# Will this change to a Trainium2 kernel pass its check?

The kernel runs 4 model parts in a row (moonenc, mixerb, ret350, qwenmoe) on the 8 cores of one Trainium2 chip. It is written with Tile and Bass and kept as a source tree under src/, which a build step joins into one file. The check builds it, runs it in the instruction-level simulator with the race detector on, and compares the outputs with a reference. The source before the change passes.

## The change

~~~diff
--- a/src/common/columns.py
+++ b/src/common/columns.py
@@ -1,7 +1,7 @@
 from concourse import bass
 from src.common.types import BF16, F32
-AT = {"r_a": (0, 8), "r_m": (8, 8), "m_c": (16, 6), "mb_c": (22, 6), "q_a": (28, 16), "q_bq": (44, 2), "q_bk": (46, 2), "own": (48, 1)}
-ROWS = 49
+AT = {"r_a": (0, 8), "r_m": (8, 8), "m_c": (16, 6), "mb_c": (22, 6), "q_a": (28, 16), "own": (44, 1)}
+ROWS = 45
 def plan():
     return [("cols", [128, ROWS], F32)]
 def plan_rows():
@@ -15,10 +15,6 @@
     for name, n in (("r_a", "ret350_g_a"), ("r_m", "ret350_g_m"), ("m_c", "mixerb_g_c0"), ("mb_c", "mixerb_b_c0"), ("q_a", "qwenmoe_g_a")):
         first, count = AT[name]
         engine.dma_start(out=rows[first : first + count, :], in_=ins[n].rearrange("(b p) -> b p", p=128))
-    for name, n in (("q_bq", "qwenmoe_b_q"), ("q_bk", "qwenmoe_b_k")):
-        first, count = AT[name]
-        dst = rows[first : first + count, :].rearrange("two (h d) -> two h d", h=2)
-        engine.dma_start(out=dst, in_=ins[n].rearrange("(h two d) -> two h d", h=2, two=2))
 def load_own(k, engine, rows, src, segments):
     for at, n, first in segments:
         part = src.rearrange("(o n) -> o n", o=1)[:, bass.ds(first + k.pid * n, n)]
--- a/src/common/exchange.py
+++ b/src/common/exchange.py
@@ -1,7 +1,7 @@
 from concourse import mybir
 from concourse.replica_groups import get_cc_xor_peer_info
 from src.common.types import BF16, CORES, GROUPS
-LANES = ["qkv0", "heads0", "qkv1", "heads1", "rows", "chans", "hr", "ms", "po0", "po1", "n", "mix0", "mix1", "y0", "y1", "y2", "res", "y3_0", "y3_1", "credit"]
+LANES = ["qkv0", "heads0", "qkv1", "heads1", "rows", "chans", "hr", "ms", "po0", "po1", "n", "nr", "mix0", "mix1", "y0", "y1", "y2", "res", "y3_0", "y3_1", "credit"]
 def ring_of_rows(nc):
     return [nc.dram_tensor(f"rows{i}", [8, 64 * 1024], BF16)[:, :] for i in range(2)]
 def enter(tc, landing):
--- a/src/qwenmoe/attention.py
+++ b/src/qwenmoe/attention.py
@@ -1,7 +1,7 @@
 from src.common import transposes, warm
 from src.common.types import ACT, ALU, AX
 from src.qwenmoe.config import HEADS, TOKENS
-P_READY = (6, 8, 11, 15)
+P_READY = (10, 12, 15, 19)
 FLIPPED = (5, 6, 7, 9)
 MIXED = (8, 10)
 def emit(k, s, j, t, done):
@@ -9,14 +9,16 @@
     units = [(h, u) for h in range(HEADS) for u in range(2)]
     ps = [a.bank(h, u)[:, 0 : 128 * (u + 1)] for h, u in units]
     flips = [a.bank16(*at)[:, 0 : 128 * (u + 1)].rearrange("p (c q) -> p c q", q=128) for at, (_, u) in zip(((2, 0), (2, 1), (0, 0), (0, 1)), units)]
-    nc.tensor.wait_ge(j.dve, 16)
+    nc.tensor.wait_ge(j.dve, 20)
     for i, (h, u) in enumerate(units):
         scores(nc, k, t, ps[i], h, u).then_inc(s.pe, 1)
         nc.vector.wait_ge(s.pe, i + 1)
         nc.vector.tensor_reduce(t["nm"][:, i : i + 1], ps[i], axis=AX.X, op=ALU.max, negate=True).then_inc(s.dve, 1)
-        nc.scalar.wait_ge(s.dve, i + 1)
-        total = t["qsum"][:, i : i + 1]
-        nc.scalar.activation(p(t, i), ps[i], ACT.Exp, bias=t["nm"][:, i : i + 1], accum_out=total).then_inc(s.act, 1)
+        total, rstd = t["qsum"][:, i : i + 1], t["qrs"][:, u : u + 1]
+        nc.vector.wait_ge(s.dve, 2 * i + 1)
+        nc.vector.tensor_scalar(t["nm"][:, 4 + i : 5 + i], t["nm"][:, i : i + 1], rstd, None, op0=ALU.mult).then_inc(s.dve, 1)
+        nc.scalar.wait_ge(s.dve, 2 * i + 2)
+        nc.scalar.activation(p(t, i), ps[i], ACT.Exp, bias=t["nm"][:, 4 + i : 5 + i], scale=rstd, accum_out=total).then_inc(s.act, 1)
     for i in range(2):
         norm(nc, s, t, i)
     copy(nc, s, t, flips, 0)
@@ -29,16 +31,16 @@
     warm.fill(k, 4, 3)
     for i in range(3):
         flip(nc, k, s, t, flips, i)
-    mix(nc, a, s, t, 0, 13)
+    mix(nc, a, s, t, 0, 17)
     flip(nc, k, s, t, flips, 3)
-    mix(nc, a, s, t, 1, 18)
+    mix(nc, a, s, t, 1, 22)
     for h in range(HEADS):
         nc.scalar.wait_ge(s.pe, MIXED[h])
         nc.scalar.copy(t[f"mix{h}"], a.bank(3, h)[:, 0:TOKENS]).then_inc(s.act, 1)
     done[s.act, 5] = [t["mix0"]]
-    done[s.act, 6] = [t["nm"], t["p"], t["qsum"], t["mix1"], *(x[:] for x in a.pairs)]
+    done[s.act, 6] = [t["nm"], t["qrs"], t["p"], t["qsum"], t["mix1"], *(x[:] for x in a.pairs)]
     done[s.pe, 10] = [*(t[n] for n in ("qq", "qk2", "mask", "p", "p0", "p1", "qv")), k.c["ident"], k.c["zeros"], *(x[:] for x in a.pairs)]
-    done[s.dve, 18] = [*(t[n] for n in ("nm", "qsum", "p", "p0", "p1")), *(x[:] for x in a.pairs)]
+    done[s.dve, 22] = [*(t[n] for n in ("nm", "qrs", "qsum", "p", "p0", "p1")), *(x[:] for x in a.pairs)]
 def p(t, i):
     return t["p"][:, i, 0 : 128 * (i % 2 + 1)]
 def scores(nc, k, t, ps, h, u):
--- a/src/qwenmoe/load.py
+++ b/src/qwenmoe/load.py
@@ -3,6 +3,9 @@
 from src.qwenmoe.config import HEADS, MASK, NB, SCALE
 def small(k, t):
     nc, ins = k.nc, k.ins
+    for j, n in enumerate(("b_q", "b_k")):
+        src = ins["qwenmoe_" + n].rearrange("(o h two d) -> o two h d", o=1, h=HEADS, two=2)
+        nc.sync.dma_start(out=t["b_qk"][:, j].rearrange("o two (h d) -> o two h d", h=HEADS), in_=src)
     nc.sync.dma_start(out=t["b_v"], in_=ins["qwenmoe_b_v"].rearrange("(o n) -> o n", o=1))
     for j, n in enumerate(("cos", "sin")):
         nc.sync.dma_start(out=t["qtrig"][:, j], in_=ins["qwenmoe_" + n].rearrange("(p c) n -> p c n", p=128))
--- a/src/qwenmoe/plan.py
+++ b/src/qwenmoe/plan.py
@@ -3,6 +3,7 @@
 from src.qwenmoe.config import COLS, HEADS, NB, OWN, ROT, TOKENS
 SMALL = [
     ("b_v", [1, COLS], BF16),
+    ("b_qk", [1, 2, 2, 128], BF16),
     ("mask", [128, 128], BF16),
     ("qtrig", [128, 2, 2, ROT], BF16),
     ("qcos", [128, TOKENS], BF16),
@@ -13,8 +14,12 @@
 RAW = [2 * NB, COLS]
 WORK = [
     ("qsq", [128, NB, OWN], BF16),
-    ("qcol", [OWN, 2 + OWN], F32),
-    ("nT", [128, NB, OWN], BF16),
+    ("qcol", [OWN, 4], F32),
+    ("qrow", [1, 2 * OWN], F32),
+    ("rinv", [1, TOKENS], BF16),
+    ("qrs", [128, 2], F32),
+    ("qcos_k", [128, TOKENS], F32),
+    ("qsin_k", [128, TOKENS], F32),
     ("nk", [128, NB, TOKENS], BF16),
     ("hv", [128, 2 * NB, TOKENS], BF16),
     ("qq", [128, 2, TOKENS], BF16),
@@ -51,5 +56,6 @@
     t |= a.pack(arena.LAND - 5120, arena.LAND, [("vtmp", [128, 2, 2, COLS], F32)])
     t |= a.pack(arena.WORK, arena.LAND - 5120, WORK)
     t |= a.pack(arena.LAND, arena.TABLES_RET350, LAND)
+    t |= a.pack(arena.TABLES_RET350, arena.SLOT_A, [("qrow_all", [1, 2, 8, OWN], F32)])
     return t
 
--- a/src/qwenmoe/project.py
+++ b/src/qwenmoe/project.py
@@ -4,44 +4,61 @@
 def emit(k, s, t, done):
     nc, a, gain = k.nc, k.arena, columns.of(k, "q_a")
     src = t["n_all"].rearrange("p r (b t) -> p b r t", b=NB)
+    rstd, inverse = (t["qrow_all"][:, w].rearrange("p r f -> p (r f)") for w in range(2))
     for g in range(4):
         dst = t["nk"][:, 2 * g : 2 * g + 2].rearrange("p b (r t) -> p b r t", t=OWN)
         nc.vector.tensor_copy(dst, src[:, 2 * g : 2 * g + 2]).then_inc(s.dve, 1)
+    nc.vector.tensor_copy(t["rinv"], inverse).then_inc(s.dve, 1)
+    spread = a.bank(0, 0)[:, 0:TOKENS]
+    by_token = a.bank(0, 1)[:, 0:2]
     for j, n in enumerate(("wf_k", "wf_q")):
         for half in range(2):
+            out = a.bank(1 + j, half)[:, 0:TOKENS]
             for b in range(NB):
                 if j == 0 and half == 0 and b % 2 == 0:
                     nc.tensor.wait_ge(s.dve, b // 2 + 1)
-                out, lhs = a.bank(1 + j, half)[:, 0:TOKENS], t[n][:, b, 128 * half : 128 * half + 128]
-                mm = nc.tensor.matmul(out, lhs, t["nk"][:, b, :], start=b == 0, stop=b == NB - 1)
+                nc.tensor.matmul(out, t[n][:, b, 128 * half : 128 * half + 128], t["nk"][:, b, :], start=b == 0, stop=False)
+            if j == 0 and half == 0:
+                nc.tensor.wait_ge(s.dve, 5)
+            mm = nc.tensor.matmul(out, t["b_qk"][:, 1 - j, half, :], t["rinv"], start=False, stop=True)
         mm.then_inc(s.pe, 1)
+        if j == 0:
+            one = k.c["ones32"]
+            nc.tensor.matmul(spread, one[0:1, :], rstd, start=True, stop=True)
+            for u in range(2):
+                mm = nc.tensor.matmul(by_token[:, u : u + 1], rstd[:, 128 * u : 128 * u + 128], one[0:1, 0:1], start=u == 0, stop=True, skip_group_check=True)
+            mm.then_inc(s.pe, 1)
+    nc.vector.wait_ge(s.pe, 2)
+    for n in ("qcos", "qsin"):
+        nc.vector.tensor_tensor(t[n + "_k"], t[n], spread, op=ALU.mult).then_inc(s.dve, 1)
+    nc.vector.tensor_copy(t["qrs"], by_token).then_inc(s.dve, 1)
     for b in range(2 * NB):
         dst = t["hv"][:, b].rearrange("p (r t) -> p r t", t=OWN)
         nc.scalar.activation(dst, src[:, b % NB], ACT.Copy, scale=gain[:, b : b + 1]).then_inc(s.act, 1)
     for u in range(2):
         ps = a.bank(3, u)[:, 0:COLS]
-        nc.tensor.matmul(ps, k.c["ones"][0:1, :], t["b_v"], start=True, stop=False)
+        nc.tensor.matmul(ps, t["rinv"][:, u * 128 : u * 128 + 128], t["b_v"], start=True, stop=False)
         for b in range(2 * NB):
             if u == 0:
                 nc.tensor.wait_ge(s.act, b + 1)
             mm = nc.tensor.matmul(ps, t["hv"][:, b, u * 128 : u * 128 + 128], t["raw_v"][:, b, :], start=False, stop=b == 2 * NB - 1)
         mm.then_inc(s.pe, 1)
-        nc.scalar.wait_ge(s.pe, 3 + u)
-        nc.scalar.copy(t["qv"][:, u, :], ps).then_inc(s.act, 1)
-    turn(nc, s, t, a.bank(1), t["qk2"], columns.of(k, "q_bk"), (t["qcos"], t["qsin"]), 1, 4)
-    turn(nc, s, t, a.bank(2), t["qq"], columns.of(k, "q_bq"), (t["qcos_s"], t["qsin_s"]), 2, 10)
-    done[s.pe, 4] = [*(t[n] for n in ("wf_k", "wf_q", "raw_v", "nk", "hv", "b_v")), k.c["ones"], *(a.pairs[i][:] for i in (1, 2, 3))]
-    done[s.act, 18] = [t["n_all"], t["hv"], k.c["cols"], t["qv"], a.pairs[3][:]]
-    names = ("n_all", "nk", "qk2", "qq", "qcos", "qsin", "qcos_s", "qsin_s", "qta", "qtb")
-    done[s.dve, 16] = [*(t[n] for n in names), k.c["cols"], a.pairs[1][:], a.pairs[2][:]]
-def turn(nc, s, t, ps, out, bias, tables, pe, dve):
+        nc.scalar.wait_ge(s.pe, 4 + u)
+        nc.scalar.wait_ge(s.dve, 8)
+        nc.scalar.activation(t["qv"][:, u, :], ps, ACT.Copy, scale=t["qrs"][:, u : u + 1]).then_inc(s.act, 1)
+    turn(nc, s, t, a.bank(1), t["qk2"], (t["qcos_k"], t["qsin_k"]), 2, 8)
+    turn(nc, s, t, a.bank(2), t["qq"], (t["qcos_s"], t["qsin_s"]), 3, 14)
+    done[s.pe, 5] = [*(t[n] for n in ("wf_k", "wf_q", "raw_v", "nk", "hv", "b_v", "b_qk", "rinv", "qrow_all")), k.c["ones32"], *(p[:] for p in a.pairs)]
+    done[s.act, 18] = [t["n_all"], t["hv"], k.c["cols"], t["qv"], t["qrs"], a.pairs[3][:]]
+    names = ("n_all", "nk", "qk2", "qq", "qcos", "qsin", "qcos_s", "qsin_s", "qcos_k", "qsin_k", "qrs", "rinv", "qrow_all", "qta", "qtb")
+    done[s.dve, 20] = [*(t[n] for n in names), *(a.pairs[i][:] for i in range(3))]
+def turn(nc, s, t, ps, out, tables, pe, dve):
     c, sn = tables
     nc.vector.wait_ge(s.pe, pe)
     for half, last in ((0, ALU.subtract), (1, ALU.add)):
         nc.vector.wait_ge(s.dve, dve + 3 * half)
-        this, other = bias[:, half : half + 1], bias[:, 1 - half : 2 - half]
-        nc.vector.scalar_tensor_tensor(t["qta"], ps[:, half, 0:TOKENS], this, c, op0=ALU.add, op1=ALU.mult).then_inc(s.dve, 1)
-        nc.vector.scalar_tensor_tensor(t["qtb"], ps[:, 1 - half, 0:TOKENS], other, sn, op0=ALU.add, op1=ALU.mult).then_inc(s.dve, 1)
+        nc.vector.tensor_tensor(t["qta"], ps[:, half, 0:TOKENS], c, op=ALU.mult).then_inc(s.dve, 1)
+        nc.vector.tensor_tensor(t["qtb"], ps[:, 1 - half, 0:TOKENS], sn, op=ALU.mult).then_inc(s.dve, 1)
         nc.vector.wait_ge(s.dve, dve + 3 * half + 2)
         nc.vector.tensor_tensor(out[:, half, :], t["qta"], t["qtb"], op=last).then_inc(s.dve, 1)
 
--- a/src/qwenmoe/rows.py
+++ b/src/qwenmoe/rows.py
@@ -1,17 +1,29 @@
-from src.common import norm, warm
+from src.common import norm
 from src.common.types import ALU
 from src.qwenmoe.config import EPS, HALF_WIDTH, NB, OWN
-def emit(k, s, y, t, y2T, done):
-    nc, a = k.nc, k.arena
-    x, ps = y2T[:, :, 32:64], a.bank(0, 0)
+def emit(k, s, y, t, x, done):
+    nc, a, col = k.nc, k.arena, t["qcol"]
+    ps, rows = a.bank(0, 0)[0:OWN, 0:1], a.bank(0, 1)[0:1, 0 : 2 * OWN]
     nc.vector.wait_ge(y.dve, 2)
     nc.vector.tensor_tensor(t["qsq"], x, x, op=ALU.mult).then_inc(s.dve, 1)
-    warm.fill(k, 4, 2)
     nc.tensor.wait_ge(s.dve, 1)
-    norm.columns(k, s, ps, [t["qsq"][:, b, :] for b in range(NB)], t["qcol"], 1 / HALF_WIDTH, EPS, 0, 1, 0, 2)
+    for b in range(NB):
+        mm = nc.tensor.matmul(ps, t["qsq"][:, b, :], k.c["ones"][:, 0:1], start=b == 0, stop=b == NB - 1)
+    mm.then_inc(s.pe, 1)
+    nc.vector.wait_ge(s.pe, 1)
+    nc.vector.tensor_scalar(col[:, 2:3], ps, 1 / HALF_WIDTH, EPS, op0=ALU.mult, op1=ALU.add).then_inc(s.dve, 1)
+    nc.gpsimd.wait_ge(s.dve, 2)
+    norm.power(k, s, col[:, 0:1], col[:, 2:3])
+    nc.vector.wait_ge(s.pool, 1)
+    nc.vector.wait_ge(s.dve, 2)
+    nc.vector.tensor_tensor(col[:, 1:2], col[:, 0:1], col[:, 2:3], op=ALU.mult).then_inc(s.dve, 1)
+    nc.tensor.wait_ge(s.dve, 3)
+    for i in range(2):
+        mm = nc.tensor.matmul(rows[:, i * OWN : i * OWN + OWN], col[:, i : i + 1], k.c["ident32"][0:OWN, 0:OWN], start=i == 0, stop=True, skip_group_check=True)
+    mm.then_inc(s.pe, 1)
     nc.vector.wait_ge(s.pe, 2)
-    nc.vector.tensor_tensor(t["nT"], x, ps[:, 0:OWN].unsqueeze(1).to_broadcast([128, NB, OWN]), op=ALU.mult).then_inc(s.dve, 1)
-    done[s.pool, 1] = [t["qcol"], k.c["minus_half"]]
-    done[s.pe, 2] = [t["qsq"], t["qcol"], k.c["ones"], k.c["zeros"], k.c["ones32"], a.pairs[0][:], a.pairs[2][:]]
-    done[s.dve, 4] = [y2T, k.c["ident32"], t["qsq"], t["qcol"], t["nT"], a.pairs[0][:]]
+    nc.vector.tensor_copy(t["qrow"], rows).then_inc(s.dve, 1)
+    done[s.pool, 1] = [col, k.c["minus_half"]]
+    done[s.pe, 2] = [t["qsq"], col, k.c["ones"], k.c["ident32"], a.pairs[0][:]]
+    done[s.dve, 4] = [t["qsq"], col, t["qrow"], a.pairs[0][:]]
 
--- a/src/qwenmoe/run.py
+++ b/src/qwenmoe/run.py
@@ -1,9 +1,10 @@
 from src.common import exchange, ticks
 from src.qwenmoe import attention, output, project, rows
-def rows_out(k, t, y2, done):
-    rows.emit(k, k.ticks[1], k.ticks[2], t, y2, done)
-def send_rows(k, t):
-    exchange.gather(k, "n", t["n_all"], t["nT"].rearrange("p b t -> p (b t)"), "R p f -> S p R f")
+def rows_out(k, t, x, done):
+    rows.emit(k, k.ticks[1], k.ticks[2], t, x, done)
+def send_rows(k, t, x):
+    exchange.gather(k, "n", t["n_all"], x.rearrange("p b t -> p (b t)"), "R p f -> S p R f")
+    exchange.gather(k, "nr", t["qrow_all"], t["qrow"], "R p (w f) -> S p w R f", sizes={"w": 2})
 def residual_out(k, t, y2):
     exchange.gather(k, "res", k.res, y2[32:64, :], "R p f -> S R p f")
     output.residual(k, t)
--- a/src/ret350/ffn.py
+++ b/src/ret350/ffn.py
@@ -62,17 +62,21 @@
     mm.then_inc(s.pe, 1)
     nc.vector.wait_ge(s.pe, 1)
     for j in range(2):
-        nc.vector.tensor_copy(t["y2T"][:, 4 * j : 4 * j + 4], x2[j]).then_inc(s.dve, 1)
+        nc.vector.tensor_copy(t["y2N"][:, 4 * j : 4 * j + 4], x2[j][:, :, OWN // 2 : OWN]).then_inc(s.dve, 1)
     done[s.pe, 1] = [t["rhid"], t["rw_down"], k.arena.pairs[3][:]]
-    done[s.dve, 2] = [t["y2T"], k.arena.pairs[3][:]]
+    done[s.dve, 2] = [t["y2N"]]
 def rows(k, s, t, done):
-    nc, a = k.nc, k.arena
-    ps = a.bank16(1, 0)[0:OWN, :]
-    for b in range(RB):
-        mm = nc.tensor.transpose(ps[:, b * 128 : b * 128 + 128], t["y2T"][:, b, :], k.c["ident"])
+    nc, a, x2 = k.nc, k.arena, banks(k.arena)
+    ps = a.bank16(1, 0)
+    for j in range(2):
+        nc.vector.tensor_copy(t["y2M"][:, 4 * j : 4 * j + 4], x2[j][:, :, 0 : OWN // 2]).then_inc(s.dve, 1)
+    nc.tensor.wait_ge(s.dve, 2)
+    for n, at in (("y2M", slice(0, OWN // 2)), ("y2N", slice(OWN // 2, OWN))):
+        for b in range(RB):
+            mm = nc.tensor.transpose(ps[at, b * 128 : b * 128 + 128], t[n][:, b, :], k.c["ident"])
     mm.then_inc(s.pe, 1)
     nc.vector.wait_ge(s.pe, 1)
-    nc.vector.tensor_copy(t["y2"], ps).then_inc(s.dve, 1)
-    done[s.pe, 1] = [t["y2T"], k.c["ident"], a.pairs[1][:]]
-    done[s.dve, 1] = [t["y2"], a.pairs[1][:]]
+    nc.vector.tensor_copy(t["y2"], ps[0:OWN, :]).then_inc(s.dve, 1)
+    done[s.pe, 1] = [t["y2M"], k.c["ident"], a.pairs[1][:]]
+    done[s.dve, 3] = [t["y2"], t["y2M"], a.pairs[1][:], a.pairs[3][:]]
 
--- a/src/ret350/plan.py
+++ b/src/ret350/plan.py
@@ -83,7 +83,7 @@
     turns = arena.LAND - 4096
     t |= a.pack(arena.WORK + 12288, turns, WORK) | a.pack(turns, arena.LAND, TURN)
     t |= a.pack(turns, arena.LAND, NORM)
-    t |= a.pack(arena.HAND, arena.HAND + 1664, [("y2T", [128, RB, OWN], BF16)])
+    t |= a.pack(arena.HAND, arena.HAND + 1664, [(n, [128, RB, OWN // 2], BF16) for n in ("y2M", "y2N")])
     t |= a.pack(arena.LAND, arena.LAND_MIXERB, LAND)
     return t
 
--- a/src/schedule.py
+++ b/src/schedule.py
@@ -32,7 +32,7 @@
     me, layers = moonenc_plan.place(k.arena)
     mx, rt, qw = mixerb_plan.place(k.arena), ret350_plan.place(k.arena), qwenmoe_plan.place(k.arena)
     landing = [w[n] for w in layers for n in ("qkv_all", "mix_all")] + [mx["h_all"], mx["z_all"], rt["hr_all"], rt["po0_all"], rt["po1_all"], rt["ms_all"]]
-    landing += [qw["n_all"], qw["mix0_all"], qw["mix1_all"], qw["y3_0_all"], qw["y3_1_all"], k.res, *k.rows]
+    landing += [qw["n_all"], qw["qrow_all"], qw["mix0_all"], qw["mix1_all"], qw["y3_0_all"], qw["y3_1_all"], k.res, *k.rows]
     with tc.manual_schedule(), exchange.enter(tc, landing) as k.cc:
         nc, own = k.nc, moonenc_config.SEGMENTS
         l0, l1 = (moonenc_load.weights(k, w, i) for i, w in enumerate(layers))
@@ -114,9 +114,9 @@
         with ticks.section(k, "ret_qwen") as done:
             qwenmoe_load.fold_k(k, k.ticks[3], qw, done)
             ret350.down(k, rt, done)
-            qwenmoe.rows_out(k, qw, rt["y2T"], done)
+            qwenmoe.rows_out(k, qw, rt["y2N"], done)
             ret350.flip(k, rt, done)
-        qwenmoe.send_rows(k, qw)
+        qwenmoe.send_rows(k, qw, rt["y2N"])
         stream.issue(k, nc.sync, qwenmoe_load.weight(k, qw, "w_o", "qw_o"), after="n")
         warm.run(k, 20, 3)
         qwenmoe_load.fold_q(k, k.ticks[0], qw)
~~~

## Review

The change moves the Qwen row norm past the gather: rows.py computes a qrow of norms, send_rows in run.py gathers y2N raw and that qrow, and project.py scales later. The first question is how src/schedule.py orders the ret_qwen section and the sends.

~~~text
$ cat -n src/schedule.py | sed -n '99,160p'
99	        ret350.send_rows(k, rt, mx["y1T"])
100	        ret350.fold_late(k, rt)
101	        warm.run(k, 20, 3)
102	        stream.issue(k, nc.sync, lr[5:9], after="hr")
103	        stream.issue(k, nc.sync, qwenmoe_load.weight(k, qw, "w_k", "raw"))
104	        ret350.retain(k, rt)
105	        warm.run(k, 17, 0)
106	        stream.issue(k, nc.sync, lr[9:], after="po1")
107	        stream.issue(k, nc.sync, qwenmoe_load.weight(k, qw, "w_q", "raw_q"))
108	        stream.issue(k, nc.sync, qwenmoe_load.weight(k, qw, "w_v", "raw_v"))
109	        ret350.up(k, rt, mx["y1T"])
110	        tables.load(k, ACT.Exp)
111	        y0 = exchange.rows_to_rank0(k, "y0", 0, mx["xm"][:, 0:416], k.outs[0], own)
112	        y1 = exchange.rows_to_rank0(k, "y1", 1, mx["y1"], k.outs[1], own)
113	        exchange.to_rank0(k, [y0, y1])
114	        with ticks.section(k, "ret_qwen") as done:
115	            qwenmoe_load.fold_k(k, k.ticks[3], qw, done)
116	            ret350.down(k, rt, done)
117	            qwenmoe.rows_out(k, qw, rt["y2T"], done)
118	            ret350.flip(k, rt, done)
119	        qwenmoe.send_rows(k, qw)
120	        stream.issue(k, nc.sync, qwenmoe_load.weight(k, qw, "w_o", "qw_o"), after="n")
121	        warm.run(k, 20, 3)
122	        qwenmoe_load.fold_q(k, k.ticks[0], qw)
123	        exchange.store(k, [y0, y1])
124	        qwenmoe.residual_out(k, qw, rt["y2"])
125	        exchange.give_credit(k, "credit", k.rows[0])
126	        qwenmoe.attend(k, qw)
127	        warm.run(k, 11, 2)
128	        y2 = exchange.rows_to_rank0(k, "y2", 0, rt["y2"], k.outs[2], ret350_config.SEGMENTS)
129	        exchange.to_rank0(k, [y2], credit="credit")
130	        exchange.store(k, [y2])
131	        qwenmoe.finish(k, qw)
~~~

Where does each region of the arena lie, in particular TABLES_RET350, SLOT_A, HAND and WORK?

~~~text
$ cat -n src/common/arena.py | sed -n '1,80p'
1	import math
2	from src.common.types import BF16, BYTES, F32
3	SLAB = 207 * 1024
4	CONST = 0
5	SMALL_MOONENC, SMALL_MIXERB, SMALL_RET350, SMALL_QWENMOE = 5632, 8832, 14208, 14720
6	CONST_TAIL = 4096
7	HAND = 20096
8	WORK = 27392
9	SPARE = WORK + 23040
10	LAND = 60416
11	LAND_MIXERB = LAND + 18944
12	TABLES_RET350 = LAND + 22016
13	SLOT_A = 90240
14	SLOT_B = SLOT_A + 37440
15	SLOT_C = SLOT_B + 37440
16	class Arena:
17	    def __init__(self, nc):
18	        self.nc = nc
19	        self.base = -(-nc.sbuf_base // 64) * 64
20	        nc.alloc_sbuf_tensor("slab", [128, (SLAB + 64) // 2], BF16)
21	        self.pairs = [nc.alloc_psum_tensor(f"pair{i}", [128, 1024], F32) for i in range(4)]
22	    def put(self, name, shape, dtype, offset):
23	        assert offset % 32 == 0, (name, offset)
24	        assert offset + math.prod(shape[1:]) * BYTES[dtype] <= SLAB, (name, offset)
25	        flat = self.nc.alloc_sbuf_tensor_at(
26	            name, [shape[0], math.prod(shape[1:])], dtype, offset=self.base + offset
27	        )
28	        return flat[:] if len(shape) == 2 else split(flat[:], shape[1:])
29	    def pack(self, base, limit, rows):
30	        out, at = {}, base
31	        for name, shape, dtype in rows:
32	            out[name] = self.put(name, shape, dtype, at)
33	            at += -(-math.prod(shape[1:]) * BYTES[dtype] // 32) * 32
34	        assert at <= limit, (base, at, limit)
35	        return out
36	    def bank(self, pair, half=None):
37	        t = self.pairs[pair]
38	        return split(t[:], [2, 512]) if half is None else t[:, half * 512 : half * 512 + 512]
39	    def bank16(self, pair, half):
40	        return self.bank(pair, half).bitcast(BF16)
41	def split(ap, dims):
42	    names = "abcdef"[: len(dims)]
43	    sizes = dict(zip(names, dims))
44	    return ap.rearrange(f"p ({' '.join(names)}) -> p {' '.join(names)}", **sizes)
~~~

Which tiles of the Qwen part are packed where in src/qwenmoe/plan.py before the change?

~~~text
$ cat -n src/qwenmoe/plan.py | sed -n '1,60p'
1	from src.common import arena
2	from src.common.types import BF16, F32
3	from src.qwenmoe.config import COLS, HEADS, NB, OWN, ROT, TOKENS
4	SMALL = [
5	    ("b_v", [1, COLS], BF16),
6	    ("mask", [128, 128], BF16),
7	    ("qtrig", [128, 2, 2, ROT], BF16),
8	    ("qcos", [128, TOKENS], BF16),
9	    ("qsin", [128, TOKENS], BF16),
10	    ("qcos_s", [128, TOKENS], F32),
11	    ("qsin_s", [128, TOKENS], F32),
12	]
13	RAW = [2 * NB, COLS]
14	WORK = [
15	    ("qsq", [128, NB, OWN], BF16),
16	    ("qcol", [OWN, 2 + OWN], F32),
17	    ("nT", [128, NB, OWN], BF16),
18	    ("nk", [128, NB, TOKENS], BF16),
19	    ("hv", [128, 2 * NB, TOKENS], BF16),
20	    ("qq", [128, 2, TOKENS], BF16),
21	    ("qk2", [128, 2, TOKENS], BF16),
22	    ("qta", [128, TOKENS], F32),
23	    ("qtb", [128, TOKENS], F32),
24	    ("qv", [128, 2, COLS], BF16),
25	    ("nm", [128, 8], F32),
26	    ("qsum", [128, 8], F32),
27	    ("p", [128, 4, TOKENS], BF16),
28	    ("p0", [128, HEADS, TOKENS], BF16),
29	    ("p1", [128, HEADS, 128], BF16),
30	    ("mix0", [128, TOKENS], BF16),
31	    ("mix1", [128, TOKENS], BF16),
32	    ("res", [128, 2, COLS], BF16),
33	    ("y3_0", [128, COLS], BF16),
34	    ("y3_1", [128, COLS], BF16),
35	]
36	LAND = [
37	    ("n_all", [128, 8, NB * OWN], BF16),
38	    ("mix0_all", [128, 8, TOKENS], BF16),
39	    ("mix1_all", [128, 8, TOKENS], BF16),
40	    ("y3_0_all", [128, 8, COLS], BF16),
41	    ("y3_1_all", [128, 8, COLS], BF16),
42	]
43	def place(a):
44	    t = a.pack(arena.SMALL_QWENMOE, arena.HAND, SMALL)
45	    tail = arena.SLOT_C + 32768
46	    t |= a.pack(tail, arena.SLAB, [("raw", [128, *RAW], BF16), ("wf_k", [128, NB, COLS], BF16)])
47	    t |= a.pack(arena.WORK + 10240, arena.WORK + 12288, [("ftmp", [128, 2, COLS], F32)])
48	    t |= a.pack(arena.SLOT_A + 32768, arena.SLOT_B, [("wf_q", [128, NB, COLS], BF16)])
49	    on = [("raw_q", [128, *RAW], BF16), ("raw_v", [128, *RAW], BF16), ("qw_o", [128, *RAW], BF16)]
50	    t |= a.pack(arena.SLOT_B, arena.SLOT_B + 24576, on)
51	    t |= a.pack(arena.LAND - 5120, arena.LAND, [("vtmp", [128, 2, 2, COLS], F32)])
52	    t |= a.pack(arena.WORK, arena.LAND - 5120, WORK)
53	    t |= a.pack(arena.LAND, arena.TABLES_RET350, LAND)
54	    return t
~~~

Which tiles of ret350 lie in HAND, WORK and below SLOT_A?

~~~text
$ cat -n src/ret350/plan.py | sed -n '1,80p'
1	from src.common import arena
2	from src.common.types import BF16, F32, I32
3	from src.ret350.config import FB, FF, HALF, NB, OWN, Q, QK, RB, TOKENS, V, WIDTH
4	SMALL = [
5	    ("inv_k", [128, 4], F32),
6	    ("qms", [128, 2], F32),
7	    ("qrs", [128, 2], F32),
8	    ("ld16", [1, 1], BF16),
9	    ("ld", [128, 1], F32),
10	    ("off0", [128, 2, 4], I32),
11	    ("off1", [128, 8], F32),
12	    ("off", [128, 4], F32),
13	    ("sel", [128, 2, OWN], BF16),
14	]
15	SCRATCH = [
16	    ("gap0", [128, Q], I32),
17	    ("gap1", [128, Q], F32),
18	    ("gap2", [128, Q], F32),
19	    ("trig", [128, 2, 4, HALF], BF16),
20	]
21	TABLES = [
22	    ("cos_k", [HALF, TOKENS], BF16),
23	    ("sin_k", [HALF, TOKENS], BF16),
24	    ("cos_q", [HALF, Q], BF16),
25	    ("sin_q", [HALF, Q], BF16),
26	    ("fade", [128, 4, Q], F32),
27	]
28	WEIGHTS = [
29	    ("rw_q", [128, RB, QK], BF16),
30	    ("rw_k", [128, RB, QK], BF16),
31	    ("rw_v", [128, RB, V], BF16),
32	    ("rw_g", [128, RB, V], BF16),
33	    ("rw_o", [128, 4, WIDTH], BF16),
34	]
35	ROWS = [
36	    ("hk", [128, NB, TOKENS], BF16),
37	    ("hq", [128, NB, Q], BF16),
38	]
39	WORK = [
40	    ("vv", [128, 4, V], BF16),
41	    ("th", [128, 2, V], F32),
42	    ("sg", [128, 2, V], BF16),
43	    ("rp", [128, 4, Q], BF16),
44	    ("hrT", [128, RB, OWN], BF16),
45	    ("q2", [128, 2, Q], BF16),
46	    ("k2", [128, 2, TOKENS], BF16),
47	]
48	NORM = [
49	    ("sq", [128, RB, OWN], BF16),
50	    ("xg", [128, RB, OWN], F32),
51	    ("col", [OWN, 2 + OWN], F32),
52	]
53	TURN = [
54	    ("ta", [128, TOKENS], F32),
55	    ("tb", [128, TOKENS], F32),
56	]
57	LATE = [
58	    ("m", [128, 2, V], BF16),
59	    ("mT", [128, 4, Q], BF16),
60	    ("po0", [128, WIDTH], BF16),
61	    ("po1", [128, WIDTH], BF16),
62	    ("rhid", [128, FB, OWN], BF16),
63	]
64	LAND = [
65	    ("hr_all", [128, 8, NB * OWN], BF16),
66	    ("po0_all", [128, WIDTH], BF16),
67	    ("po1_all", [128, WIDTH], BF16),
68	    ("ms_all", [1, 8, OWN], F32),
69	]
70	def place(a):
71	    t = a.pack(arena.SMALL_RET350, arena.SMALL_QWENMOE, SMALL)
72	    t |= a.pack(arena.CONST_TAIL, arena.SMALL_MOONENC, [("ms", [1, OWN], F32), ("msq", [1, Q], F32)])
73	    t |= a.pack(arena.HAND + 5248, arena.WORK, [("y2", [OWN, WIDTH], BF16)])
74	    t |= a.pack(arena.SPARE, arena.SPARE + 5632, SCRATCH)
75	    t["gap3"] = a.put("gap3", [128, Q], F32, arena.SPARE)
76	    t |= a.pack(arena.TABLES_RET350, arena.SLOT_A, TABLES)
77	    t |= a.pack(arena.SLOT_B, arena.SLOT_C, WEIGHTS)
78	    t |= a.pack(arena.SLOT_C, arena.SLAB, [("rw_up", [128, RB, FF], BF16)])
79	    t |= a.pack(arena.SLOT_A, arena.SLOT_B, [("rw_down", [128, FB, WIDTH], BF16)])
80	    t |= a.pack(arena.WORK, arena.WORK + 12288, ROWS)
~~~

qrs now names tiles in two plans and qrow_all overlaps TABLES. Candidate hazards: duplicate name, TABLES reuse, changed WORK offsets, y2N release, tick counts, PSUM pairs 0 and 3, early nr landing. For the PSUM and y2 hazards, what do down and rows in src/ret350/ffn.py read and increment, and on which banks?

~~~text
$ cat -n src/ret350/ffn.py | sed -n '1,80p'
1	from src.common import columns, norm, warm
2	from src.common.types import ACT, ALU
3	from src.ret350.config import EPS_RMS, FB, OWN, RB, WIDTH
4	def banks(a):
5	    return [a.bank(3, j)[:, 0 : 4 * OWN].rearrange("p (b t) -> p b t", t=OWN) for j in range(2)]
6	def up(k, s, t, y1T):
7	    nc, a = k.nc, k.arena
8	    x2, ps = banks(a), a.bank(2, 0)
9	    gain = columns.of(k, "r_m")
10	    done = {}
11	    with k.tc.tile_critical(name="ret_up", done=done):
12	        for j, out, at in ((0, x2[0], slice(0, 4)), (1, x2[1][:, 0:2], slice(4, 6)), (1, x2[1][:, 2:4], slice(0, 2))):
13	            first = at.start != 0 or j == 0
14	            nc.tensor.matmul(out, k.c["ident"], y1T[:, at, 0:OWN], start=first, stop=False, skip_group_check=True)
15	        for u in range(2):
16	            for b in range(RB):
17	                part = t[f"po{u}_all"][:, b * 128 : b * 128 + 128]
18	                mm = nc.tensor.matmul(x2[b // 4][:, b % 4], part, t["sel"][:, u, :], start=False, stop=False, skip_group_check=True)
19	        mm.then_inc(s.pe, 1)
20	        nc.scalar.wait_ge(s.pe, 1)
21	        nc.vector.wait_ge(s.pe, 1)
22	        for i in range(2):
23	            if i == 1:
24	                nc.scalar.wait_ge(s.dve, 1)
25	                nc.vector.wait_ge(s.act, 1)
26	            at = slice(4 * i, 4 * i + 4)
27	            nc.scalar.activation(t["sq"][:, at], x2[i], ACT.Square).then_inc(s.act, 1)
28	            at = slice(4 - 4 * i, 8 - 4 * i)
29	            nc.vector.tensor_tensor(t["xg"][:, at], x2[1 - i], gain[:, at].unsqueeze(2).to_broadcast([128, 4, OWN]), op=ALU.mult).then_inc(s.dve, 1)
30	        warm.fill(k, 5, 1)
31	        nc.tensor.wait_ge(s.act, 2)
32	        norm.columns(k, s, ps, [t["sq"][:, b, :] for b in range(RB)], t["col"], 1 / WIDTH, EPS_RMS, 1, 2, 0, 1)
33	        nc.vector.wait_ge(s.pe, 3)
34	        for j in range(2):
35	            at = slice(4 * j, 4 * j + 4)
36	            each = ps[:, 0:OWN].unsqueeze(1).to_broadcast([128, 4, OWN])
37	            nc.vector.tensor_tensor(t["hrT"][:, at], t["xg"][:, at], each, op=ALU.mult).then_inc(s.dve, 1)
38	        warm.fill(k, 3, 1)
39	        nc.tensor.wait_ge(s.dve, 6)
40	        for g in range(2):
41	            ps = a.bank(1, g)
42	            for m in range(8 * g, 8 * g + 8):
43	                out = ps[:, (m % 8) * OWN : (m % 8) * OWN + OWN]
44	                for b in range(RB):
45	                    lhs = t["rw_up"][:, b, m * 128 : m * 128 + 128]
46	                    mm = nc.tensor.matmul(out, lhs, t["hrT"][:, b, :], start=m % 8 == 0 and b == 0, stop=b == RB - 1, skip_group_check=True)
47	            mm.then_inc(s.pe, 1)
48	            nc.scalar.wait_ge(s.pe, 4 + g)
49	            ps = ps.rearrange("p (m t) -> p m t", t=OWN)
50	            nc.scalar.activation(t["rhid"][:, 8 * g : 8 * g + 8, :], ps, ACT.Gelu_apprx_tanh).then_inc(s.act, 1)
51	        done[s.pool, 1] = [t["col"], k.c["minus_half"]]
52	        done[s.act, 2] = [t["sq"], a.pairs[3][:]]
53	        done[s.act, 4] = [t["rhid"], a.pairs[1][:]]
54	        done[s.pe, 5] = [y1T, *(t[n] for n in ("sel", "po0_all", "po1_all", "sq", "col", "hrT", "rw_up")), *(k.c[n] for n in ("ident", "ones", "zeros", "ones32")), *(a.pairs[i][:] for i in (1, 2, 3))]
55	        done[s.dve, 6] = [k.c["ident32"], *(t[n] for n in ("xg", "col", "hrT")), k.c["cols"], a.pairs[2][:], a.pairs[3][:]]
56	def down(k, s, t, done):
57	    nc, x2 = k.nc, banks(k.arena)
58	    for m in range(FB):
59	        for b in range(RB):
60	            lhs = t["rw_down"][:, m, b * 128 : b * 128 + 128]
61	            mm = nc.tensor.matmul(x2[b // 4][:, b % 4], lhs, t["rhid"][:, m, :], start=False, stop=m == FB - 1, skip_group_check=True)
62	    mm.then_inc(s.pe, 1)
63	    nc.vector.wait_ge(s.pe, 1)
64	    for j in range(2):
65	        nc.vector.tensor_copy(t["y2T"][:, 4 * j : 4 * j + 4], x2[j]).then_inc(s.dve, 1)
66	    done[s.pe, 1] = [t["rhid"], t["rw_down"], k.arena.pairs[3][:]]
67	    done[s.dve, 2] = [t["y2T"], k.arena.pairs[3][:]]
68	def rows(k, s, t, done):
69	    nc, a = k.nc, k.arena
70	    ps = a.bank16(1, 0)[0:OWN, :]
71	    for b in range(RB):
72	        mm = nc.tensor.transpose(ps[:, b * 128 : b * 128 + 128], t["y2T"][:, b, :], k.c["ident"])
73	    mm.then_inc(s.pe, 1)
74	    nc.vector.wait_ge(s.pe, 1)
75	    nc.vector.tensor_copy(t["y2"], ps).then_inc(s.dve, 1)
76	    done[s.pe, 1] = [t["y2T"], k.c["ident"], a.pairs[1][:]]
77	    done[s.dve, 1] = [t["y2"], a.pairs[1][:]]
~~~

Which semaphores do ret350.down and ret350.flip pass?

~~~text
$ cat -n src/ret350/run.py | sed -n '1,80p'
1	from src.common import exchange, ticks
2	from src.ret350 import ffn, head, load, mix, rows
3	def rows_out(k, t, y1T, done):
4	    rows.emit(k, k.ticks[2], k.ticks[1], t, y1T, done, first=(2, 9))
5	def send_rows(k, t, y1T):
6	    exchange.gather(k, "hr", t["hr_all"], y1T.rearrange("p b t -> p (b t)"), "R p f -> S p R f")
7	    exchange.gather(k, "ms", t["ms_all"], t["ms"], "R p f -> S p R f")
8	def fold_late(k, t):
9	    with ticks.section(k, "ret_fold") as done:
10	        load.fold_rows(k, k.ticks[3], t, ("w_v", "w_g"), done)
11	def retain(k, t):
12	    with ticks.section(k, "ret_head") as done:
13	        head.emit(k, k.ticks[2], t, done)
14	        mix.emit(k, k.ticks[0], k.ticks[2], t, done)
15	    for u in range(2):
16	        exchange.scatter(k, f"po{u}", t[f"po{u}_all"], t[f"po{u}"], "R (S i) f -> S (R i) f", sizes={"i": 16})
17	def up(k, t, y1T):
18	    ffn.up(k, k.ticks[1], t, y1T)
19	def down(k, t, done):
20	    ffn.down(k, k.ticks[2], t, done)
21	def flip(k, t, done):
22	    ffn.rows(k, k.ticks[0], t, done)
~~~

What did the old project.py place in each bank, and how did its counts run?

~~~text
$ cat -n src/qwenmoe/project.py | sed -n '1,60p'
1	from src.common import columns
2	from src.common.types import ACT, ALU
3	from src.qwenmoe.config import COLS, NB, OWN, TOKENS
4	def emit(k, s, t, done):
5	    nc, a, gain = k.nc, k.arena, columns.of(k, "q_a")
6	    src = t["n_all"].rearrange("p r (b t) -> p b r t", b=NB)
7	    for g in range(4):
8	        dst = t["nk"][:, 2 * g : 2 * g + 2].rearrange("p b (r t) -> p b r t", t=OWN)
9	        nc.vector.tensor_copy(dst, src[:, 2 * g : 2 * g + 2]).then_inc(s.dve, 1)
10	    for j, n in enumerate(("wf_k", "wf_q")):
11	        for half in range(2):
12	            for b in range(NB):
13	                if j == 0 and half == 0 and b % 2 == 0:
14	                    nc.tensor.wait_ge(s.dve, b // 2 + 1)
15	                out, lhs = a.bank(1 + j, half)[:, 0:TOKENS], t[n][:, b, 128 * half : 128 * half + 128]
16	                mm = nc.tensor.matmul(out, lhs, t["nk"][:, b, :], start=b == 0, stop=b == NB - 1)
17	        mm.then_inc(s.pe, 1)
18	    for b in range(2 * NB):
19	        dst = t["hv"][:, b].rearrange("p (r t) -> p r t", t=OWN)
20	        nc.scalar.activation(dst, src[:, b % NB], ACT.Copy, scale=gain[:, b : b + 1]).then_inc(s.act, 1)
21	    for u in range(2):
22	        ps = a.bank(3, u)[:, 0:COLS]
23	        nc.tensor.matmul(ps, k.c["ones"][0:1, :], t["b_v"], start=True, stop=False)
24	        for b in range(2 * NB):
25	            if u == 0:
26	                nc.tensor.wait_ge(s.act, b + 1)
27	            mm = nc.tensor.matmul(ps, t["hv"][:, b, u * 128 : u * 128 + 128], t["raw_v"][:, b, :], start=False, stop=b == 2 * NB - 1)
28	        mm.then_inc(s.pe, 1)
29	        nc.scalar.wait_ge(s.pe, 3 + u)
30	        nc.scalar.copy(t["qv"][:, u, :], ps).then_inc(s.act, 1)
31	    turn(nc, s, t, a.bank(1), t["qk2"], columns.of(k, "q_bk"), (t["qcos"], t["qsin"]), 1, 4)
32	    turn(nc, s, t, a.bank(2), t["qq"], columns.of(k, "q_bq"), (t["qcos_s"], t["qsin_s"]), 2, 10)
33	    done[s.pe, 4] = [*(t[n] for n in ("wf_k", "wf_q", "raw_v", "nk", "hv", "b_v")), k.c["ones"], *(a.pairs[i][:] for i in (1, 2, 3))]
34	    done[s.act, 18] = [t["n_all"], t["hv"], k.c["cols"], t["qv"], a.pairs[3][:]]
35	    names = ("n_all", "nk", "qk2", "qq", "qcos", "qsin", "qcos_s", "qsin_s", "qta", "qtb")
36	    done[s.dve, 16] = [*(t[n] for n in names), k.c["cols"], a.pairs[1][:], a.pairs[2][:]]
37	def turn(nc, s, t, ps, out, bias, tables, pe, dve):
38	    c, sn = tables
39	    nc.vector.wait_ge(s.pe, pe)
40	    for half, last in ((0, ALU.subtract), (1, ALU.add)):
41	        nc.vector.wait_ge(s.dve, dve + 3 * half)
42	        this, other = bias[:, half : half + 1], bias[:, 1 - half : 2 - half]
43	        nc.vector.scalar_tensor_tensor(t["qta"], ps[:, half, 0:TOKENS], this, c, op0=ALU.add, op1=ALU.mult).then_inc(s.dve, 1)
44	        nc.vector.scalar_tensor_tensor(t["qtb"], ps[:, 1 - half, 0:TOKENS], other, sn, op0=ALU.add, op1=ALU.mult).then_inc(s.dve, 1)
45	        nc.vector.wait_ge(s.dve, dve + 3 * half + 2)
46	        nc.vector.tensor_tensor(out[:, half, :], t["qta"], t["qtb"], op=last).then_inc(s.dve, 1)
~~~

Which waits in src/qwenmoe/attention.py rest on the counts of project, and how do P_READY and the norms count?

~~~text
$ cat -n src/qwenmoe/attention.py | sed -n '1,80p'
1	from src.common import transposes, warm
2	from src.common.types import ACT, ALU, AX
3	from src.qwenmoe.config import HEADS, TOKENS
4	P_READY = (6, 8, 11, 15)
5	FLIPPED = (5, 6, 7, 9)
6	MIXED = (8, 10)
7	def emit(k, s, j, t, done):
8	    nc, a = k.nc, k.arena
9	    units = [(h, u) for h in range(HEADS) for u in range(2)]
10	    ps = [a.bank(h, u)[:, 0 : 128 * (u + 1)] for h, u in units]
11	    flips = [a.bank16(*at)[:, 0 : 128 * (u + 1)].rearrange("p (c q) -> p c q", q=128) for at, (_, u) in zip(((2, 0), (2, 1), (0, 0), (0, 1)), units)]
12	    nc.tensor.wait_ge(j.dve, 16)
13	    for i, (h, u) in enumerate(units):
14	        scores(nc, k, t, ps[i], h, u).then_inc(s.pe, 1)
15	        nc.vector.wait_ge(s.pe, i + 1)
16	        nc.vector.tensor_reduce(t["nm"][:, i : i + 1], ps[i], axis=AX.X, op=ALU.max, negate=True).then_inc(s.dve, 1)
17	        nc.scalar.wait_ge(s.dve, i + 1)
18	        total = t["qsum"][:, i : i + 1]
19	        nc.scalar.activation(p(t, i), ps[i], ACT.Exp, bias=t["nm"][:, i : i + 1], accum_out=total).then_inc(s.act, 1)
20	    for i in range(2):
21	        norm(nc, s, t, i)
22	    copy(nc, s, t, flips, 0)
23	    norm(nc, s, t, 2)
24	    copy(nc, s, t, flips, 1)
25	    norm(nc, s, t, 3)
26	    for i in (2, 3):
27	        copy(nc, s, t, flips, i)
28	    nc.tensor.wait_ge(j.act, 18)
29	    warm.fill(k, 4, 3)
30	    for i in range(3):
31	        flip(nc, k, s, t, flips, i)
32	    mix(nc, a, s, t, 0, 13)
33	    flip(nc, k, s, t, flips, 3)
34	    mix(nc, a, s, t, 1, 18)
35	    for h in range(HEADS):
36	        nc.scalar.wait_ge(s.pe, MIXED[h])
37	        nc.scalar.copy(t[f"mix{h}"], a.bank(3, h)[:, 0:TOKENS]).then_inc(s.act, 1)
38	    done[s.act, 5] = [t["mix0"]]
39	    done[s.act, 6] = [t["nm"], t["p"], t["qsum"], t["mix1"], *(x[:] for x in a.pairs)]
40	    done[s.pe, 10] = [*(t[n] for n in ("qq", "qk2", "mask", "p", "p0", "p1", "qv")), k.c["ident"], k.c["zeros"], *(x[:] for x in a.pairs)]
41	    done[s.dve, 18] = [*(t[n] for n in ("nm", "qsum", "p", "p0", "p1")), *(x[:] for x in a.pairs)]
42	def p(t, i):
43	    return t["p"][:, i, 0 : 128 * (i % 2 + 1)]
44	def scores(nc, k, t, ps, h, u):
45	    rows, n = slice(64 * h, 64 * h + 64), 128 * (u + 1)
46	    for half in range(2):
47	        q, key = t["qq"][rows, half, u * 128 : u * 128 + 128], t["qk2"][rows, half, 0:n]
48	        nc.tensor.matmul(ps, q, key, start=half == 0, stop=False, skip_group_check=True)
49	    return nc.tensor.matmul(ps[:, n - 128 : n], k.c["ident"], t["mask"], start=False, stop=True, skip_group_check=True)
50	def norm(nc, s, t, i):
51	    total = t["qsum"][:, i : i + 1]
52	    nc.vector.wait_ge(s.act, i + 1)
53	    nc.vector.reciprocal(total, total).then_inc(s.dve, 1)
54	    nc.vector.wait_ge(s.dve, P_READY[i] - 1)
55	    nc.vector.tensor_scalar(p(t, i), p(t, i), total, None, op0=ALU.mult).then_inc(s.dve, 1)
56	def flip(nc, k, s, t, flips, i):
57	    nc.tensor.wait_ge(s.dve, P_READY[i])
58	    transposes.blocks(nc, flips[i], p(t, i), k.c["ident"], 128).then_inc(s.pe, 1)
59	def copy(nc, s, t, flips, i):
60	    h, u = i // 2, i % 2
61	    nc.vector.wait_ge(s.pe, FLIPPED[i])
62	    nc.vector.tensor_copy(t["p0"][:, h, u * 128 : u * 128 + 128], flips[i][:, 0, :]).then_inc(s.dve, 1)
63	    if u == 1:
64	        nc.vector.tensor_copy(t["p1"][:, h, :], flips[i][:, 1, :]).then_inc(s.dve, 1)
65	def mix(nc, a, s, t, h, dve):
66	    out, cols = a.bank(3, h)[:, 0:TOKENS], slice(128 * h, 128 * h + 128)
67	    nc.tensor.wait_ge(s.dve, dve)
68	    nc.tensor.matmul(out, t["qv"][:, 0, cols], t["p0"][:, h, :], start=True, stop=False, skip_group_check=True)
69	    mm = nc.tensor.matmul(out[:, 128:256], t["qv"][:, 1, cols], t["p1"][:, h, :], start=False, stop=True, skip_group_check=True)
70	    mm.then_inc(s.pe, 1)
~~~

Counts in project and attention add up on the printed lines: project DVE 5+3+12 gives 20, PE 5; attention DVE 8+14=22. Open: section semantics, the untracked y2N reads, landing rules. Where do docs describe tile_critical and done?

~~~text
$ grep -rnE 'tile_critical|done=|shared_outs' docs
(library or docs, not printed)
~~~

docs/trainium-docs/programming-models/02-tile.md lines 118 to 160 describe critical sections. What does done demand of a read tile such as y2N that no later key lists?

~~~text
$ cat -n docs/trainium-docs/programming-models/02-tile.md | sed -n '116,172p'
(library or docs, not printed)
~~~

On the ret350 side, what do po0 and po1 depend on in mix?

~~~text
$ cat -n src/ret350/mix.py | sed -n '1,70p'
1	from src.common import norm, transposes, warm
2	from src.common.types import ACT, ALU
3	from src.ret350.config import EPS_LN
4	def emit(k, s, h, t, done):
5	    nc, a = k.nc, k.arena
6	    mix = a.bank(3)
7	    outs = [a.bank(1), a.bank(2)]
8	    mv = k.c["mv"]
9	    nc.tensor.wait_ge(h.dve, 28)
10	    nc.tensor.wait_ge(h.act, 4)
11	    for u in range(2):
12	        for c in range(4):
13	            mm = nc.tensor.matmul(mix[:, u, :], t["rp"][:, c, u * 128 : u * 128 + 128], t["vv"][:, c, :], start=c == 0, stop=c == 3)
14	        mm.then_inc(s.pe, 1)
15	    for u in range(2):
16	        nc.vector.wait_ge(s.pe, 1 + u)
17	        nc.vector.bn_stats(k.c["stats"][:, 6 * u : 6 * u + 6], mix[:, u, :]).then_inc(s.dve, 1)
18	        nc.vector.wait_ge(s.dve, 3 * u + 1)
19	        nc.vector.bn_aggr(mv[:, 4 * u : 4 * u + 2], k.c["stats"][:, 6 * u : 6 * u + 6]).then_inc(s.dve, 1)
20	        nc.vector.wait_ge(s.dve, 3 * u + 2)
21	        nc.vector.wait_ge(h.dve, 29 + u)
22	        mean = mv[:, 4 * u : 4 * u + 1]
23	        nc.vector.scalar_tensor_tensor(t["m"][:, u, :], mix[:, u, :], mean, t["sg"][:, u, :], op0=ALU.subtract, op1=ALU.mult).then_inc(s.dve, 1)
24	    by_u = mv.rearrange("p (u f) -> p f u", f=4)
25	    nc.vector.scalar_tensor_tensor(by_u[:, 2, :], t["qms"], EPS_LN / 4, by_u[:, 1, :], op0=ALU.mult, op1=ALU.add).then_inc(s.dve, 1)
26	    nc.gpsimd.wait_ge(s.dve, 7)
27	    norm.power(k, s, by_u[:, 3, :], by_u[:, 2, :])
28	    nc.gpsimd.wait_ge(s.pool, 1)
29	    nc.gpsimd.tensor_tensor(by_u[:, 3, :], by_u[:, 3, :], t["qrs"], op=ALU.mult).then_inc(s.pool, 1)
30	    for u in range(2):
31	        ps = a.bank16(0, u)[:, 0:512].rearrange("p (j q) -> p j q", q=128)
32	        warm.fill(k, 5 - 4 * u, 1)
33	        nc.tensor.wait_ge(s.dve, 3 * u + 3)
34	        transposes.blocks(nc, ps, t["m"][:, u, :], k.c["ident"], 128).then_inc(s.pe, 1)
35	        nc.vector.wait_ge(s.pe, 3 + u)
36	        nc.vector.tensor_copy(t["mT"][:, :, u * 128 : u * 128 + 128], ps).then_inc(s.dve, 1)
37	    for u in range(2):
38	        nc.tensor.wait_ge(s.dve, 8 + u)
39	        for half in range(2):
40	            for j in range(4):
41	                lhs, rhs = t["mT"][:, j, u * 128 : u * 128 + 128], t["rw_o"][:, j, half * 512 : half * 512 + 512]
42	                mm = nc.tensor.matmul(outs[u][:, half, :], lhs, rhs, start=j == 0, stop=j == 3)
43	        mm.then_inc(s.pe, 1)
44	    for u in range(2):
45	        po = t[f"po{u}"].rearrange("p (h n) -> p h n", h=2)
46	        scale = mv[:, 4 * u + 3 : 4 * u + 4]
47	        nc.scalar.wait_ge(s.pe, 5 + u)
48	        nc.scalar.wait_ge(s.pool, 2)
49	        nc.scalar.activation(po[:, 0], outs[u][:, 0, :], ACT.Copy, scale=scale).then_inc(s.act, 1)
50	        nc.vector.wait_ge(s.pe, 5 + u)
51	        nc.vector.wait_ge(s.pool, 2)
52	        nc.vector.tensor_scalar(po[:, 1], outs[u][:, 1, :], scale, None, op0=ALU.mult).then_inc(s.dve, 1)
53	    done[s.pool, 2] = [mv, t["qrs"], k.c["minus_half"]]
54	    done[s.act, 1] = [t["po0"]]
55	    done[s.act, 2] = [t["po1"], mv, a.pairs[1][:], a.pairs[2][:]]
56	    done[s.dve, 10] = [t["po0"]]
57	    done[s.pe, 6] = [t["rp"], t["vv"], t["m"], t["mT"], t["rw_o"], k.c["ident"], k.c["zeros"], *(p[:] for p in a.pairs)]
58	    done[s.dve, 11] = [k.c["stats"], mv, t["m"], t["sg"], t["mT"], t["po1"], t["qms"], *(p[:] for p in a.pairs)]
~~~

mix.py shows po0 and po1 depend on rp, so peers' later rows follow its readers. In src/ret350/head.py, which engines read cos_k, sin_k and fade, and does each read come before rp?

~~~text
$ cat -n src/ret350/head.py | sed -n '1,80p'
1	from concourse import bass
2	from src.common import columns, norm
3	from src.common.types import ACT, ALU
4	from src.ret350.config import NB, OWN, Q, TOKENS
5	def emit(k, s, t, done):
6	    nc, a = k.nc, k.arena
7	    kps, qps = a.bank(1), a.bank(2)
8	    vps = [a.bank(3, 0), a.bank(3, 1), a.bank(0, 0), a.bank(0, 1)]
9	    spread(k, s, t)
10	    for b in range(NB):
11	        nc.tensor.wait_ge(s.dve, b + 1)
12	        for j in range(2):
13	            mm = nc.tensor.matmul(kps[:, j, :], parity(t["rw_k"], j)[:, b], t["hk"][:, b, :], start=b == 0, stop=b == NB - 1)
14	    mm.then_inc(s.pe, 1)
15	    nc.tensor.wait_ge(s.dve, 8)
16	    for j in range(2):
17	        for b in range(NB):
18	            mm = nc.tensor.matmul(qps[:, j, 0:Q], parity(t["rw_q"], j)[:, b], t["hq"][:, b, :], start=b == 0, stop=b == NB - 1)
19	    mm.then_inc(s.pe, 1)
20	    for c, ps in enumerate(vps):
21	        for b in range(NB):
22	            lhs = t["hk"][:, b, c * 128 : c * 128 + 128]
23	            mm = nc.tensor.matmul(ps, lhs, t["rw_v"][:, b, :], start=b == 0, stop=b == NB - 1)
24	        mm.then_inc(s.pe, 1)
25	        nc.scalar.wait_ge(s.pe, 3 + c)
26	        nc.scalar.copy(t["vv"][:, c, :], ps).then_inc(s.act, 1)
27	    turn(nc, s, t, kps, t["k2"], "k", TOKENS, 1, 10)
28	    turn(nc, s, t, qps, t["q2"], "q", Q, 2, 16)
29	    nc.tensor.wait_ge(s.act, 3)
30	    norms(k, s, t, vps[2])
31	    nc.tensor.wait_ge(s.dve, 22)
32	    for c in range(4):
33	        ps = kps[:, c // 2, (c % 2) * Q : (c % 2) * Q + Q]
34	        for j in range(2):
35	            lhs = t["k2"][:, j, c * 128 : c * 128 + 128]
36	            mm = nc.tensor.matmul(ps, lhs, t["q2"][:, j, :], start=c % 2 == 0 and j == 0, stop=j == 1, skip_group_check=True)
37	        if c % 2 == 1:
38	            mm.then_inc(s.pe, 1)
39	    for u in range(2):
40	        for b in range(NB):
41	            lhs = t["hq"][:, b, u * 128 : u * 128 + 128]
42	            mm = nc.tensor.matmul(qps[:, u, :], lhs, t["rw_g"][:, b, :], start=b == 0, stop=b == NB - 1)
43	        mm.then_inc(s.pe, 1)
44	    nc.vector.wait_ge(s.dve, 23)
45	    for c in range(4):
46	        nc.vector.wait_ge(s.pe, 8 + c // 2)
47	        ps = kps[:, c // 2, (c % 2) * Q : (c % 2) * Q + Q]
48	        out, inv = t["rp"][:, c, :], t["inv_k"][:, c : c + 1]
49	        nc.vector.scalar_tensor_tensor(out, ps, inv, t["fade"][:, c, :], op0=ALU.mult, op1=ALU.mult).then_inc(s.dve, 1)
50	    for u in range(2):
51	        nc.scalar.wait_ge(s.pe, 10 + u)
52	        nc.scalar.wait_ge(s.pool, 1)
53	        nc.scalar.activation(t["th"][:, u, :], qps[:, u, :], ACT.Tanh, scale=t["qrs"][:, u : u + 1]).then_inc(s.act, 1)
54	        nc.vector.wait_ge(s.act, 5 + u)
55	        nc.vector.scalar_tensor_tensor(t["sg"][:, u, :], t["th"][:, u, :], 1.0, qps[:, u, :], op0=ALU.add, op1=ALU.mult).then_inc(s.dve, 1)
56	    done[s.act, 2] = [a.pairs[3][:]]
57	    done[s.act, 4] = [t["vv"], a.pairs[0][:]]
58	    done[s.act, 6] = [t["th"], t["qrs"], a.pairs[2][:]]
59	    done[s.pool, 1] = [t["qms"], t["qrs"], k.c["minus_half"]]
60	    done[s.pe, 7] = [t["ms_all"], t["msq"], k.c["ones32"], t["rw_v"], a.pairs[3][:], a.pairs[0][:]]
61	    done[s.pe, 9] = [t["k2"], t["q2"], a.pairs[1][:]]
62	    done[s.pe, 11] = [*(t[n] for n in ("rw_k", "rw_q", "rw_g", "hk", "hq")), a.pairs[2][:]]
63	    done[s.dve, 24] = [*(t[n] for n in ("hr_all", "ms_all", "msq", "qms")), k.c["cols"], a.pairs[0][:]]
64	    tables = ("cos_k", "sin_k", "cos_q", "sin_q", "fade")
65	    done[s.dve, 28] = [*(t[n] for n in ("hk", "hq", "k2", "q2", "ta", "tb", "rp", "inv_k", *tables)), a.pairs[1][:]]
66	    done[s.dve, 30] = [t["sg"], t["th"], a.pairs[2][:]]
67	def spread(k, s, t):
68	    nc, gain = k.nc, columns.of(k, "r_a")
69	    src = t["hr_all"].rearrange("p r (b g) -> p b r g", b=NB)
70	    for b in range(NB):
71	        dst = t["hk"][:, b].rearrange("p (r g) -> p r g", g=OWN)
72	        if b < 2:
73	            nc.vector.tensor_copy(dst, src[:, b]).then_inc(s.dve, 1)
74	        else:
75	            nc.vector.tensor_scalar(dst, src[:, b], gain[:, b : b + 1], None, op0=ALU.mult).then_inc(s.dve, 1)
76	    by_core = t["hk"].rearrange("p b (r g) -> p b r g", g=OWN)
77	    dst = t["hq"].rearrange("p b (u r i) -> p u b r i", u=2, i=16)
78	    nc.vector.wait_ge(s.dve, NB)
79	    for u in range(2):
80	        at = bass.ds(k.half * 32 + 16 * u, 16)
~~~

head.py reads the tables on DVE before rp, ahead of po. Open points are the repeated qrs name and the library's encoding of the nr pattern. Does the changed kernel build and match the reference?

## Verdict

1. The change gathers unnormalized y2N and two per-token rows, then applies the norm after projection.
2. Counts: project DVE gives 4+1+3+12=20 and PE 5, matching its waits; attention DVE gives 8+14=22, and 10, 12, 15, 19, 17 and 22 fall on their producers.
3. Memory: the small tiles end at 14720+5376=20096, which is HAND. WORK ends within 55296. y2N keeps bytes of the former y2T.
4. qrow_all takes 2048 bytes of partition 0, those of cos_k and sin_k there (1024 each). head.py has DVE read them before rp; mix.py makes po from rp; a peer needs po before it can send nr. That orders the landing.
5. y2N is finished at DVE tick 2. Its later PE and DVE reads are not listed, but no later writer of those bytes was seen. PE waits in rows.emit and in flip follow that write.
6. PSUM: pair 3 is released at flip's DVE tick 3; pair 0 is reused by scores only after DVE 20.
7. Values: bias times the inverse norm, later times the norm, restores the bias.
8. Weighing most, and open: qrs is placed twice under one name. By 02-tile.md line 154, tensors that share a name are not aliases of each other, and the bytes differ, so it likely builds. The nr pattern resembles ms and po, but its encoding was not read.

Forecast: passes.

## The check

~~~text
tile_stack_moonenc_mixerb_ret350_qwenmoe.py: 48 modules, 1828 lines
Relative error of output 0 in the simulator: 4.227e-03
Relative error of output 1 in the simulator: 5.051e-03
Relative error of output 2 in the simulator: 7.279e-03
Relative error of output 3 in the simulator: 8.016e-03
1 passed
~~~

## What the pass rests on

The check passed, so the repeated qrs name and the nr pattern both built and ran. Scaling V by t["qrs"] on ACT rests on the wait nc.scalar.wait_ge(s.dve, 8) in project.py. With that wait gone, does anything else order the DVE write before the ACT read?

In src/qwenmoe/project.py the DVE copy from by_token into t["qrs"] is DVE increment 8 (four nk copies, rinv, qcos_k, qsin_k, qrs). ACT reads qrs as the scale of each V copy. Its other wait, s.pe at 4+u, follows PE work that waits for DVE 5 at most, so it does not cover increment 8. Without the wait on DVE 8 nothing in the section orders the write before the read, and the race detector should report a data race on qrs between DVE and ACT.

~~~diff
--- a/src/qwenmoe/project.py
+++ b/src/qwenmoe/project.py
@@ -44,7 +44,6 @@
             mm = nc.tensor.matmul(ps, t["hv"][:, b, u * 128 : u * 128 + 128], t["raw_v"][:, b, :], start=False, stop=b == 2 * NB - 1)
         mm.then_inc(s.pe, 1)
         nc.scalar.wait_ge(s.pe, 4 + u)
-        nc.scalar.wait_ge(s.dve, 8)
         nc.scalar.activation(t["qv"][:, u, :], ps, ACT.Copy, scale=t["qrs"][:, u : u + 1]).then_inc(s.act, 1)
     turn(nc, s, t, a.bank(1), t["qk2"], (t["qcos_k"], t["qsin_k"]), 2, 8)
     turn(nc, s, t, a.bank(2), t["qq"], (t["qcos_s"], t["qsin_s"]), 3, 14)
~~~

A data race is likely: the simulator's race detector should stop the run with RaceCondition between the DVE write of qrs and the ACT activation that scales qv; the build itself should succeed.

~~~text
tile_stack_moonenc_mixerb_ret350_qwenmoe.py: 48 modules, 1827 lines
E   concourse.bass_interp.WorkerRaceCondition: Worker process crashed during simulation: 1 (exit code 1), 2 (exit code 1), 3 (exit code 1), 4 (exit code 1), 5 (exit code 1), 6 (exit code 1), 7 (exit code 1), 8 (exit code 1)
E   Worker 1 raised bass_rust.RaceCondition: Single-core race (core 0)
E   READ(timed_kernel/qrs_246) without proper synchronization with prior op WRITE(timed_kernel/qrs_246) which is DVE instruction #226, but this READ is only synchronized with DVE instructions through #223.
E   Prior Instruction I-4307 : DVE TensorCopy out=[dt.float32@timed_kernel/qrs_246_set:[[2, 128], [1, 2]]] in=[dt.float32@pair0_set+512:[[1024, 128], [1, 2]]]  update:S[dve2]++1 layer=timed_kernel
E   Current Instruction I-4358 : ACT Activation wait:S[warm]>=10 out=[dt.bfloat16@timed_kernel/qv_255_set:[[512, 128], [1, 256]]] in=[dt.float32@pair3_set:[[1024, 128], [1, 256]], 0, dt.float32@timed_kernel/qrs_246_set:[[2, 128], [1, 1]], 0] func=ActivationFunctionType.Copy  update:S[act2]++1 layer=timed_kernel
E   Prior WRITE AP: PhysicalAccessPattern(ap=[[2, 128], [1, 2]], offset=0, dtype=dt.float32, dynamic_ap_info=None, memref='timed_kernel/qrs_246', memsetref='timed_kernel/qrs_246_set', shape_register=None, bass_ap=None)
E   Current READ AP: PhysicalAccessPattern(ap=[[2, 128], [1, 1]], offset=0, dtype=dt.float32, dynamic_ap_info=None, memref='timed_kernel/qrs_246', memsetref='timed_kernel/qrs_246_set', shape_register=None, bass_ap=None)
E   Shadow view of prior WRITE:1798
E   Shadow view of current READ:1851
E   Prior Instruction Traceback:
E     File "test_sim_stack_moonenc_mixerb_ret350_qwenmoe.py", line 1161, in test_tile_stack_moonenc_mixerb_ret350_qwenmoe
E       _rtest()
E     File "test_sim_stack_moonenc_mixerb_ret350_qwenmoe.py", line 867, in test_tile_stack_moonenc_mixerb_ret350_qwenmoe
E       _ret = tile_stack_moonenc_mixerb_ret350_qwenmoe_kernel(tc, ins, outs)
E     File "src/main.py:8, in tile_stack_moonenc_mixerb_ret350_qwenmoe_kernel
E       schedule__run(tc, ins, outs)
E     File "src/schedule.py:126, in schedule__run
E       qwenmoe_run__attend(k, qw)
E     File "src/qwenmoe/run.py:13, in qwenmoe_run__attend
E       qwenmoe_project__emit(k, k.ticks[2], t, done)
E     File "src/qwenmoe/project.py:34, in qwenmoe_project__emit
E       nc.vector.tensor_copy(t["qrs"], by_token).then_inc(s.dve, 1)
E   Current Instruction Traceback:
E     File "test_sim_stack_moonenc_mixerb_ret350_qwenmoe.py", line 1161, in test_tile_stack_moonenc_mixerb_ret350_qwenmoe
E       _rtest()
E     File "test_sim_stack_moonenc_mixerb_ret350_qwenmoe.py", line 867, in test_tile_stack_moonenc_mixerb_ret350_qwenmoe
E       _ret = tile_stack_moonenc_mixerb_ret350_qwenmoe_kernel(tc, ins, outs)
E     File "src/main.py:8, in tile_stack_moonenc_mixerb_ret350_qwenmoe_kernel
E       schedule__run(tc, ins, outs)
E     File "src/schedule.py:126, in schedule__run
E       qwenmoe_run__attend(k, qw)
E     File "src/qwenmoe/run.py:13, in qwenmoe_run__attend
E       qwenmoe_project__emit(k, k.ticks[2], t, done)
E     File "src/qwenmoe/project.py:47, in qwenmoe_project__emit
E       nc.scalar.activation(t["qv"][:, u, :], ps, common_types__ACT.Copy, scale=t["qrs"][:, u : u + 1]).then_inc(s.act, 1)
E   caused by RuntimeError: in instruction I-4358: OpDebugInfo(OpDebugInfoData { op_name: None, tensorizer_id: None, filename: Some("tile_stack_moonenc_mixerb_ret350_qwenmoe.py"), lineno: Some(1138), bass_funcname: Some("qwenmoe_project__emit"), kernel_name: Some("test_tile_stack_moonenc_mixerb_ret350_qwenmoe:timed_kernel"), 
E   (The other workers' errors are in this exception's `raised`, and on stderr.)
1 failed
~~~

## Why

In the changed src/qwenmoe/project.py, DVE copies by_token into t["qrs"] as the section's eighth s.dve increment, and ACT waits for s.dve at 8 before it scales V by that tile into t["qv"]. The changed kernel passed. With only that wait removed, worker 1 raised RaceCondition: the write of qrs was DVE instruction 226, while the ACT read was synchronized with DVE only through 223. The remaining wait on s.pe at 4+u did not cover the write. The runs do not isolate the rest of the change, such as the nr gather into qrow_all or the shifted counts in attention.py. In these runs, ACT's read of the scale tile that DVE wrote in the same section held with a wait reaching that write's increment, and failed when the remaining waits reached only an earlier one.

Read before the verdict: src/schedule.py:99-160, src/common/arena.py:1-80, src/qwenmoe/plan.py:1-60, src/ret350/plan.py:1-80, src/ret350/ffn.py:1-80, src/ret350/run.py:1-80, src/qwenmoe/project.py:1-60, src/qwenmoe/attention.py:1-80, docs/trainium-docs/programming-models/02-tile.md:116-172, src/ret350/mix.py:1-70, src/ret350/head.py:1-80.
